# Will this change to a Trainium2 kernel pass its check?

The kernel runs 3 model parts in a row (gemma1b, dsv2, olmo1) on the 8 cores of one Trainium2 chip. It is written with Tile and Bass and kept as a source tree under src/, which a build step joins into one file. The check builds it, runs it in the instruction-level simulator with the race detector on, and compares the outputs with a reference. The source before the change passes.

## The change

~~~diff
--- a/src/common/arena.py
+++ b/src/common/arena.py
@@ -1,7 +1,7 @@
 from types import SimpleNamespace
 from concourse import mybir
 BF16, F32 = mybir.dt.bfloat16, mybir.dt.float32
-CONST, WORK, WEIGHT, END = 0, 8192, 62272, 212800
+CONST, WORK, WEIGHT, END = 0, 7936, 62016, 212800
 class Arena:
     def __init__(self, nc, stack):
         self.nc = nc
--- a/src/common/setup.py
+++ b/src/common/setup.py
@@ -4,7 +4,7 @@
 from src.common.consts import ALU, EPS, FAR, GAINS, LATER, ROWS
 from src.common import tables
 I32 = mybir.dt.int32
-AT = WEIGHT + 136320
+AT = WEIGHT + 138496
 TEMPS = {
     "grow": (AT, [128, 128], BF16),
     "key1": (AT + 256, [128, 8, 48], I32),
--- a/src/dsv2/ffn.py
+++ b/src/dsv2/ffn.py
@@ -3,14 +3,15 @@
 from src.dsv2.config import FIRST, HIDDEN_ROWS, OWN, TILES
 TILES_ROWS = list(enumerate(HIDDEN_ROWS))
 def prepare(env, m):
-    env.nc.gpsimd.memset(m.gu[:, 16 * 1368 :], 0.0)
+    for t in (m.gate, m.up):
+        env.nc.gpsimd.memset(t[:, 16 * 684 :], 0.0)
 def prepare_lower(env, m):
     env.nc.gpsimd.memset(m.down[:, 5, :], 0.0)
 def _lift(nc, s, m, banks, tiles, hid, a, z, tick=None):
     return ffn.lift(
         nc, s, banks, tiles, TILES,
-        lambda i, k: m.gu[:, 1368 * k + 128 * i : 1368 * k + 128 * i + 128],
-        lambda i, k: m.gu[:, 1368 * k + 684 + 128 * i : 1368 * k + 684 + 128 * i + 128],
+        lambda i, k: m.gate[:, 684 * k + 128 * i : 684 * k + 128 * i + 128],
+        lambda i, k: m.up[:, 684 * k + 128 * i : 684 * k + 128 * i + 128],
         lambda k: m.hall2[:, :, k, a:z],
         ACT.Silu, lambda i: m.act[:, i, :], lambda i: hid[: HIDDEN_ROWS[i], i, :], 8 * (z - a), tick,
     )
@@ -23,7 +24,7 @@
     )
 def first(env, m):
     nc, b = env.nc, env.banks
-    with env.lanes.section("dsv2.ffn", [m.hall2, m.gu, m.down, m.act, m.hida, m.hidb, m.parta, *b[:7]]) as s:
+    with env.lanes.section("dsv2.ffn", [m.hall2, m.gate, m.up, m.down, m.act, m.hida, m.hidb, m.parta, *b[:7]]) as s:
         nc.gpsimd.memset(m.hida[:, 5, :], 0.0)
         clear = s.pool.up(nc.gpsimd.memset(m.hidb[:, 5, :], 0.0))
         nc.vector.wait_ge(s.pool.sem, clear)
@@ -32,7 +33,7 @@
         _lower(nc, s, m, b[3:7], range(TILES), m.hida, m.parta, ready, 8 * FIRST)
 def lift_piece(env, m, first, last):
     nc, b = env.nc, env.banks
-    with env.lanes.section("dsv2.lift", [m.hall2, m.gu, m.act, m.hidb, *b[5 : 5 + min(3, last - first)]]) as s:
+    with env.lanes.section("dsv2.lift", [m.hall2, m.gate, m.up, m.act, m.hidb, *b[5 : 5 + min(3, last - first)]]) as s:
         _lift(nc, s, m, b[5:8], TILES_ROWS[first:last], m.hidb, FIRST, OWN)
 def lower_piece(env, m, first, last):
     nc, b = env.nc, env.banks
--- a/src/dsv2/layer.py
+++ b/src/dsv2/layer.py
@@ -11,8 +11,8 @@
         q = m.wq[:].rearrange("p k (h e) -> p k h e", h=2)[:, :, :, 128:192]
         s.pool.up(nc.gpsimd.tensor_copy(m.wqr[:].rearrange("p k (h e) -> p k h e", h=2), q))
 def lift_loads(env, m):
-    both = m.gu[:, : 16 * 1368].rearrange("p (k n) -> p k n", k=16)
-    return [[(m.gu, rows(env, "w_gate"), both[:, :, 0:684]), (m.gu, rows(env, "w_up"), both[:, :, 684:1368])]]
+    body = lambda t: t[:, : 16 * 684].rearrange("p (k n) -> p k n", k=16)
+    return [[(m.gate, rows(env, "w_gate"), body(m.gate))], columns(m.up, rows(env, "w_up"), 2, body(m.up))]
 def lower_loads(env, m):
     down = env.ins["dsv2_w_down"]
     body = down[:640, :].rearrange("(k p) n -> p k n", p=128)
--- a/src/dsv2/plan.py
+++ b/src/dsv2/plan.py
@@ -1,14 +1,15 @@
 from src.common.arena import BF16, F32, WEIGHT as W, WORK as A
 TABLE = {
-    "wkv": (W + 93312, [128, 16, 576], BF16),
-    "wq": (W + 111744, [128, 16, 384], BF16),
-    "lift": (W + 124032, [128, 4, 512], BF16),
-    "wo": (W + 128128, [128, 2, 2048], BF16),
-    "gu": (W, [128, 21984], BF16),
-    "down": (W + 43968, [128, 6, 2048], BF16),
-    "wqr": (W + 144512, [128, 16, 128], BF16),
+    "wkv": (W + 69312, [128, 16, 576], BF16),
+    "wq": (W + 87744, [128, 16, 384], BF16),
+    "wqr": (W + 100032, [128, 16, 128], BF16),
+    "lift": (W + 104128, [128, 4, 512], BF16),
+    "wo": (W + 108224, [128, 2, 2048], BF16),
+    "gate": (W + 116416, [128, 11040], BF16),
+    "up": (W, [128, 11040], BF16),
+    "down": (W + 22080, [128, 6, 2048], BF16),
     "wkr": (A + 25152, [128, 16, 128], BF16),
-    "hall": (W + 136320, [128, 8, 16, 32], BF16),
+    "hall": (W + 138496, [128, 8, 16, 32], BF16),
     "xg": (A + 13280, [128, 16, 32], F32),
     "sq": (A + 15328, [128, 16, 32], BF16),
     "lv": (A + 13280, [128, 4, 256], BF16),
@@ -25,11 +26,11 @@
     "kr": (A + 35040, [128, 2, 256], BF16),
     "v": (A + 36064, [128, 2, 256], BF16),
     "t": (A + 47008, [128, 2, 256], F32),
-    "sm": (W + 144512, [128, 4, 256], F32),
+    "sm": (W + 146688, [128, 4, 256], F32),
     "st": (A + 53888, [128, 16], F32),
-    "p": (W + 136320, [128, 4, 256], F32),
-    "pn": (W + 140416, [128, 4, 256], BF16),
-    "pt": (W + 142464, [128, 2, 2, 256], BF16),
+    "p": (W + 138496, [128, 4, 256], F32),
+    "pn": (W + 142592, [128, 4, 256], BF16),
+    "pt": (W + 144640, [128, 2, 2, 256], BF16),
     "part": (A + 37088, [128, 8, 16, 32], BF16),
     "sums": (A + 22848, [128, 8, 16, 32], BF16),
     "x1": (A + 32480, [128, 16, 32], F32),
--- a/src/gemma1b/plan.py
+++ b/src/gemma1b/plan.py
@@ -4,9 +4,9 @@
     "wv": (W + 4608, [128, 9, 256], BF16),
     "wq": (W + 9216, [128, 9, 256], BF16),
     "wo": (W + 13824, [128, 2, 1152], BF16),
-    "gate": (W + 46080, [128, 9, 864], BF16),
-    "up": (W + 61632, [128, 9, 864], BF16),
-    "down": (W + 77184, [128, 7, 1152], BF16),
+    "gate": (W + 22080, [128, 9, 864], BF16),
+    "up": (W + 37632, [128, 9, 864], BF16),
+    "down": (W + 53184, [128, 7, 1152], BF16),
     "xo": (A, [128, 1152], BF16),
     "xt": (A + 2304, [128, 9, 48], F32),
     "sq": (A + 4032, [128, 9, 48], BF16),
--- a/src/olmo1/layer.py
+++ b/src/olmo1/layer.py
@@ -1,10 +1,11 @@
 def loads(env, m):
     rows = lambda name: env.ins["olmo1_" + name].rearrange("(k p) n -> p k n", p=128)
     cache = lambda name: env.ins["olmo1_" + name].rearrange("b h s e -> s (b h) e")
+    wo = rows("w_o")
     return [[load] for load in (
         (m.k, cache("k_past")),
         (m.wq, rows("w_q")), (m.wk, rows("w_k")), (m.wv, rows("w_v")),
         (m.v, cache("v_past")),
-        (m.wo, rows("w_o")),
+        (m.wo0, wo[:, 0:8, :]), (m.wo1, wo[:, 8:16, :]),
     )]
 
--- a/src/olmo1/output.py
+++ b/src/olmo1/output.py
@@ -3,10 +3,10 @@
 from src.olmo1.config import SEQS
 def project(env, m):
     nc, lanes, c, b = env.nc, env.lanes, env.c, env.banks
-    with lanes.section("olmo.project", [m.mixall, m.wo, m.y, b[6]]) as s:
+    with lanes.section("olmo.project", [m.mixall, m.wo0, m.wo1, m.y, b[6]]) as s:
         for r in range(8):
             for h in range(2):
-                last = nc.tensor.matmul(b[6][:SEQS, :256], m.mixall[:, r, h, :], m.wo[:, 2 * r + h, :], start=r + h == 0, stop=r + h == 8)
+                last = nc.tensor.matmul(b[6][:SEQS, :256], m.mixall[:, r, h, :], (m.wo0, m.wo1)[r // 4][:, 2 * (r % 4) + h, :], start=r + h == 0, stop=r + h == 8)
         full = s.pe.up(last)
         nc.vector.wait_ge(s.pe.sem, full)
         s.dve.up(nc.vector.tensor_copy(m.y[:SEQS, :], b[6][:SEQS, :256]))
--- a/src/olmo1/plan.py
+++ b/src/olmo1/plan.py
@@ -1,11 +1,12 @@
 from src.common.arena import BF16, F32, WEIGHT as W, WORK as A
 TABLE = {
-    "k": (W + 68544, [128, 96, 128], BF16),
-    "v": (W + 93120, [128, 96, 128], BF16),
-    "wq": (W + 117696, [128, 16, 256], BF16),
-    "wk": (W + 125888, [128, 16, 256], BF16),
-    "wv": (W + 134080, [128, 16, 256], BF16),
-    "wo": (W + 142272, [128, 16, 256], BF16),
+    "k": (W + 71232, [128, 96, 128], BF16),
+    "v": (W + 46656, [128, 96, 128], BF16),
+    "wq": (W + 95808, [128, 16, 256], BF16),
+    "wk": (W + 104000, [128, 16, 256], BF16),
+    "wv": (W + 138496, [128, 16, 256], BF16),
+    "wo0": (W + 112192, [128, 8, 256], BF16),
+    "wo1": (W + 146688, [128, 8, 256], BF16),
     "mean": (A + 11520, [128, 6], F32),
     "cen": (A + 11552, [128, 16, 6], F32),
     "cg": (A + 11936, [128, 16, 6], F32),
--- a/src/schedule.py
+++ b/src/schedule.py
@@ -42,27 +42,12 @@
     t = setup.place(nc, env.arena)
     with tc.manual_schedule():
         gemma_attention(env, g, t)
-        g_ffn.lift(env, g)
-        env.stream.gate()
-        env.stream.run(g_layer.lower_loads(env, g))
-        more = d_layer.attention_loads(env, d)
-        env.stream.run(more[:3])
-        g_ffn.lower(env, g)
-        d_ffn.prepare(env, d)
-        dsv2_attention(env, d, g, more[3:])
-        with Round(tc, [d.sums[:], d.hall2[:]]) as r:
-            r.scatter(0, d.part[:])
-            g_fold.run(env, g, second=True)
-            d_attn_out.run(env, d)
-            env.stream.gate()
-            env.stream.run(d_layer.lower_loads(env, d)[1:])
-            r.gather(1, d.h[:])
-            env.stream.run(o_layer.loads(env, o)[:1])
-            o_cache.run(env, o)
-        store0 = g_output.run(env, g, outs[0])
+        more = gemma_ffn(env, g, d)
+        dsv2_attention(env, d, g, more)
+        store0 = dsv2_out(env, d, g, o, outs)
         d_ffn.first(env, d)
         env.stream.gate()
-        env.stream.run(o_layer.loads(env, o)[1:])
+        env.stream.run(o_layer.loads(env, o)[2:])
         y1, store1 = tail(env, d, o, outs)
         o_output.clear(env, o)
         on_rank0(tc, lambda: (store0(), o_output.residual(env, o, y1), store1()))
@@ -70,34 +55,42 @@
 def gemma_attention(env, g, t):
     nc, tc = env.nc, env.tc
     setup.load_first(nc, env.ins, env.c, t)
-    setup.load_rest(nc, env.ins, env.c, t)
     pid = nc.sync.partition_id()
     g_entry.load(nc, env.ins, g, pid)
     setup.load_own(nc, env.ins, env.c, t, pid)
     env.stream.run(g_layer.attention_loads(env, g))
     nc.scalar.preload_act_table_set(LOG_EXP)
-    setup.fill_first(nc, env.lanes, env.arena, env.c, t)
-    g_entry.run(env, g)
     with Round(tc, [g.hq[:], g.kvall[:], g.ysums[:], g.hall[:]]) as r:
+        setup.fill_first(nc, env.lanes, env.arena, env.c, t)
+        g_entry.run(env, g)
         r.scatter(0, g.hmine[:])
         g_keys.run(env, g)
         r.gather(1, g.kvo[:])
+        setup.load_rest(nc, env.ins, env.c, t)
+        setup.mask(nc, env.lanes, env.c, t)
         g_queries.run(env, g)
-        setup.mask(nc, env.lanes, env.c, t)
+        env.stream.gate()
+        env.stream.run(g_layer.lift_loads(env, g))
         g_scores.run(env, g)
-        env.stream.gate()
-        more = g_layer.lift_loads(env, g)
-        env.stream.run(more[:2])
         g_mix.run(env, g)
         r.scatter(2, g.yhead[:])
         g_attn_out.run(env, g)
         env.stream.gate()
-        env.stream.run(more[2:])
+        env.stream.run(g_layer.lower_loads(env, g))
         r.gather(3, g.h2[:])
         setup.fill_rest(nc, env.lanes, env.arena, env.c, t)
+def gemma_ffn(env, g, d):
+    g_ffn.lift(env, g)
+    env.stream.gate()
+    env.stream.run(d_layer.attention_loads(env, d))
+    d_ffn.prepare(env, d)
+    first, *more = d_layer.lift_loads(env, d)
+    env.stream.batch(*first)
+    g_ffn.lower(env, g)
+    return more
 def dsv2_attention(env, d, g, more):
     nc, tc = env.nc, env.tc
-    with Round(tc, [g.sumsa[:], d.hall[:], d.latall[:], g.sumsb[:]]) as r:
+    with Round(tc, [g.sumsa[:], d.hall[:], d.latall[:]]) as r:
         r.scatter(0, g.parta[:])
         d_layer.pack(env, d)
         nc.scalar.preload_act_table_set(GELU)
@@ -113,16 +106,26 @@
         nc.scalar.preload_act_table_set(GELU)
         g_ffn.lift_piece(env, g, 4, 7)
         nc.scalar.preload_act_table_set(LOG_EXP)
-        g_ffn.lower_piece(env, g, 0, 9)
-        r.scatter(3, g.partb[:])
         d_queries.run(env, d)
         env.stream.gate()
-        env.stream.run(d_layer.lift_loads(env, d))
         d_ffn.prepare_lower(env, d)
-        env.stream.run(d_layer.lower_loads(env, d)[:1])
+        env.stream.run(d_layer.lower_loads(env, d))
         d_keys.run(env, d)
     d_scores.run(env, d)
     d_mix.run(env, d)
+def dsv2_out(env, d, g, o, outs):
+    with Round(env.tc, [d.sums[:], d.hall2[:], g.sumsb[:]]) as r:
+        r.scatter(0, d.part[:])
+        env.stream.run(o_layer.loads(env, o)[:1])
+        g_ffn.lower_piece(env, g, 0, 9)
+        r.scatter(2, g.partb[:])
+        d_attn_out.run(env, d)
+        env.stream.gate()
+        env.stream.run(o_layer.loads(env, o)[1:2])
+        r.gather(1, d.h[:])
+        o_cache.run(env, o, 0, 48)
+        g_fold.run(env, g, second=True)
+    return g_output.run(env, g, outs[0])
 def tail(env, d, o, outs):
     nc, tc = env.nc, env.tc
     with Round(tc, [d.sumsa[:], o.hall[:], o.mixall[:], d.sumsb[:]]) as r:
@@ -137,13 +140,13 @@
         d_ffn.lift_piece(env, d, 2, 6)
         nc.scalar.preload_act_table_set(LOG_EXP)
         o_token.run(env, o)
-        d_ffn.lower_piece(env, d, 0, 4)
+        o_cache.run(env, o, 48, 96)
+        d_ffn.lower_piece(env, d, 0, 16)
+        r.scatter(3, d.partb[:])
         o_scores.run(env, o)
         o_mix.run(env, o)
         r.gather(2, o.mix[:])
-        d_ffn.lower_piece(env, d, 4, 16)
-        r.scatter(3, d.partb[:])
+        d_fold.run(env, d, second=True)
         o_output.project(env, o)
-        d_fold.run(env, d, second=True)
     return d_output.run(env, d, outs[1])
 
~~~

## Review

The diff moves the dsv2 tiles wkv, wq, wqr, lift, wo, down, hall, sm, p, pn and pt in src/dsv2/plan.py, splits gu into gate and up, and moves lower_piece of gemma past the dsv2 scores. Which offsets and shapes do the rest of the table in src/dsv2/plan.py give?

~~~text
$ cat -n src/dsv2/plan.py | sed -n '1,60p'
1	from src.common.arena import BF16, F32, WEIGHT as W, WORK as A
2	TABLE = {
3	    "wkv": (W + 93312, [128, 16, 576], BF16),
4	    "wq": (W + 111744, [128, 16, 384], BF16),
5	    "lift": (W + 124032, [128, 4, 512], BF16),
6	    "wo": (W + 128128, [128, 2, 2048], BF16),
7	    "gu": (W, [128, 21984], BF16),
8	    "down": (W + 43968, [128, 6, 2048], BF16),
9	    "wqr": (W + 144512, [128, 16, 128], BF16),
10	    "wkr": (A + 25152, [128, 16, 128], BF16),
11	    "hall": (W + 136320, [128, 8, 16, 32], BF16),
12	    "xg": (A + 13280, [128, 16, 32], F32),
13	    "sq": (A + 15328, [128, 16, 32], BF16),
14	    "lv": (A + 13280, [128, 4, 256], BF16),
15	    "h": (A + 16352, [128, 16, 32], BF16),
16	    "rs": (A + 17376, [128, 32], F32),
17	    "lat": (A + 17504, [128, 5, 32], BF16),
18	    "latg": (A + 17824, [128, 4, 32], F32),
19	    "lsq": (A + 18336, [128, 4, 32], BF16),
20	    "lrs": (A + 18592, [128, 32], F32),
21	    "mix": (A + 18720, [128, 2, 256], BF16),
22	    "latall": (A + 29920, [128, 8, 5, 32], BF16),
23	    "q": (A + 32480, [128, 3, 256], BF16),
24	    "kn": (A + 34016, [128, 2, 256], BF16),
25	    "kr": (A + 35040, [128, 2, 256], BF16),
26	    "v": (A + 36064, [128, 2, 256], BF16),
27	    "t": (A + 47008, [128, 2, 256], F32),
28	    "sm": (W + 144512, [128, 4, 256], F32),
29	    "st": (A + 53888, [128, 16], F32),
30	    "p": (W + 136320, [128, 4, 256], F32),
31	    "pn": (W + 140416, [128, 4, 256], BF16),
32	    "pt": (W + 142464, [128, 2, 2, 256], BF16),
33	    "part": (A + 37088, [128, 8, 16, 32], BF16),
34	    "sums": (A + 22848, [128, 8, 16, 32], BF16),
35	    "x1": (A + 32480, [128, 16, 32], F32),
36	    "hall2": (A + 3328, [128, 8, 16, 32], BF16),
37	    "act": (A + 34560, [128, 3, 208], F32),
38	    "hida": (A + 19744, [128, 6, 48], BF16),
39	    "hidb": (A + 20736, [128, 6, 208], BF16),
40	    "parta": (A + 23232, [128, 8, 16, 6], BF16),
41	    "sumsa": (A + 24768, [128, 8, 16, 6], BF16),
42	    "partb": (A + 37920, [128, 8, 16, 26], BF16),
43	    "sumsb": (A + 44576, [128, 8, 16, 26], BF16),
44	    "y1t": (A + 51232, [128, 16, 32], BF16),
45	    "nat": (A + 26304, [128, 2048], BF16),
46	}
~~~

The diff shows three moved gemma weights, gate, up and down, in src/gemma1b/plan.py, and a later run of g_ffn.lower_piece and g_fold in src/schedule.py. Which offsets do the other gemma tiles in src/gemma1b/plan.py have, partb, sumsb and the hidden tiles among them?

~~~text
$ cat -n src/gemma1b/plan.py | sed -n '1,60p'
1	from src.common.arena import BF16, F32, WEIGHT as W, WORK as A
2	TABLE = {
3	    "wk": (W, [128, 9, 256], BF16),
4	    "wv": (W + 4608, [128, 9, 256], BF16),
5	    "wq": (W + 9216, [128, 9, 256], BF16),
6	    "wo": (W + 13824, [128, 2, 1152], BF16),
7	    "gate": (W + 46080, [128, 9, 864], BF16),
8	    "up": (W + 61632, [128, 9, 864], BF16),
9	    "down": (W + 77184, [128, 7, 1152], BF16),
10	    "xo": (A, [128, 1152], BF16),
11	    "xt": (A + 2304, [128, 9, 48], F32),
12	    "sq": (A + 4032, [128, 9, 48], BF16),
13	    "xg": (A + 4896, [128, 9, 48], F32),
14	    "rs": (A + 49600, [128, 48], F32),
15	    "kprod": (A + 6624, [128, 4, 48], F32),
16	    "ksq": (A + 7392, [128, 2, 48], BF16),
17	    "krs": (A + 7584, [128, 48], F32),
18	    "kvo": (A + 7776, [128, 4, 48], BF16),
19	    "kvall": (A + 8160, [128, 8, 4, 48], BF16),
20	    "hmine": (A + 11232, [128, 8, 9, 24], BF16),
21	    "hq": (A + 39712, [128, 8, 9, 24], BF16),
22	    "vt": (A + 47008, [128, 2, 384], BF16),
23	    "v": (A + 43168, [128, 3, 256], BF16),
24	    "qprod": (A + 15168, [128, 4, 192], F32),
25	    "qsq": (A + 18240, [128, 2, 192], BF16),
26	    "qrs": (A + 19008, [128, 192], F32),
27	    "qt": (A + 19776, [128, 2, 192], BF16),
28	    "sm": (A + 20544, [128, 2, 384], F32),
29	    "p": (A + 23616, [128, 2, 384], F32),
30	    "pn": (A + 26688, [128, 2, 384], BF16),
31	    "pt": (A + 28224, [128, 3, 192], BF16),
32	    "st": (A + 29376, [128, 16], F32),
33	    "mix": (A + 29440, [128, 2, 192], BF16),
34	    "yhead": (A + 15168, [128, 8, 9, 24], BF16),
35	    "ysums": (A + 49792, [128, 8, 9, 24], BF16),
36	    "t": (A + 30208, [128, 9, 48], F32),
37	    "h2": (A + 31936, [128, 9, 48], BF16),
38	    "x1": (A + 45280, [128, 9, 48], F32),
39	    "hall": (A + 32800, [128, 8, 9, 48], BF16),
40	    "act": (A, [128, 3, 256], F32),
41	    "hida": (A + 3072, [128, 7, 256], BF16),
42	    "hidb": (A + 39712, [128, 7, 128], BF16),
43	    "parta": (A + 6912, [128, 8, 9, 32], BF16),
44	    "partb": (A + 41504, [128, 8, 9, 16], BF16),
45	    "sumsa": (A + 20544, [128, 8, 9, 32], BF16),
46	    "sumsb": (A + 49792, [128, 8, 9, 16], BF16),
47	    "fold": (A + 11520, [128, 9, 32], F32),
48	    "fsq": (A + 12672, [128, 9, 32], BF16),
49	    "nat": (A + 47008, [128, 1152], BF16),
50	}
~~~

The two tables show an overlap: dsv2 part covers A+37088 to A+45280, gemma hidb covers A+39712 to A+41504 and gemma partb A+41504 to A+43808. The diff runs g_ffn.lower_piece after d_mix.run. How does the arena file from the diff place such tiles?

~~~text
$ cat -n src/common/arena.py | sed -n '1,60p'
1	from types import SimpleNamespace
2	from concourse import mybir
3	BF16, F32 = mybir.dt.bfloat16, mybir.dt.float32
4	CONST, WORK, WEIGHT, END = 0, 8192, 62272, 212800
5	class Arena:
6	    def __init__(self, nc, stack):
7	        self.nc = nc
8	        self.base = -(-nc.sbuf_base // 64) * 64
9	        self.slab = stack.enter_context(nc.sbuf_tensor("arena", [128, END // 4], F32, align_bytes=64))
10	        assert nc.sbuf_base - self.base >= END, (nc.sbuf_base, self.base)
11	        self.banks = [stack.enter_context(nc.psum_tensor(f"bank{i}", [128, 512], F32)) for i in range(8)]
12	    def lay(self, prefix, table):
13	        out = {}
14	        for name, (at, shape, dtype) in table.items():
15	            size = 2 if dtype == BF16 else 4
16	            for n in shape[1:]:
17	                size *= n
18	            assert at % 32 == 0 and at + size <= END, (prefix, name, at, size)
19	            out[name] = self.nc.alloc_sbuf_tensor_at(f"{prefix}_{name}", shape, dtype, offset=self.base + at)
20	        return SimpleNamespace(**out)
21	def half(bank):
22	    return bank[:, :].bitcast(BF16)
~~~

The tables place dsv2 part over gemma hidb and partb, by the offsets of src/dsv2/plan.py line 33 and src/gemma1b/plan.py lines 42 and 44. Which lines of src name part, hidb or partb, and so which code writes dsv2 part before lower_piece reads gemma hidb?

~~~text
$ grep -rnE '\bm\.(part|hidb|partb)\b|\b[gd]\.(part|hidb|partb)\b' src
src/gemma1b/ffn.py:33:    with lanes.section("gemma.lift", [m.hall, m.gate, m.up, m.act, m.hidb, *b[: min(3, last - first)]]) as s:
src/gemma1b/ffn.py:34:        _lift(nc, s, m, b[0:3], TILES_ROWS[first:last], m.hidb, FIRST, OWN)
src/gemma1b/ffn.py:37:    with lanes.section("gemma.lower", [m.hidb, m.down, m.partb, *b[3 : 3 + min(3, last - first)]]) as s:
src/gemma1b/ffn.py:38:        _lower(nc, s, m, b[3:6], range(first, last), m.hidb, m.partb, (), 8 * (OWN - FIRST))
src/schedule.py:54:            r.scatter(0, d.part[:])
src/schedule.py:117:        r.scatter(3, g.partb[:])
src/schedule.py:145:        r.scatter(3, d.partb[:])
src/dsv2/mix.py:5:    with lanes.section("dsv2.mix", [m.v, m.pt, m.mix, m.wo, m.part, *b[:6]]) as s:
src/dsv2/mix.py:18:            lambda n: m.part[:, :, n, :], 256, lambda bank: bank.rearrange("p (c t) -> p c t", c=8),
src/dsv2/ffn.py:26:    with env.lanes.section("dsv2.ffn", [m.hall2, m.gu, m.down, m.act, m.hida, m.hidb, m.parta, *b[:7]]) as s:
src/dsv2/ffn.py:28:        clear = s.pool.up(nc.gpsimd.memset(m.hidb[:, 5, :], 0.0))
src/dsv2/ffn.py:35:    with env.lanes.section("dsv2.lift", [m.hall2, m.gu, m.act, m.hidb, *b[5 : 5 + min(3, last - first)]]) as s:
src/dsv2/ffn.py:36:        _lift(nc, s, m, b[5:8], TILES_ROWS[first:last], m.hidb, FIRST, OWN)
src/dsv2/ffn.py:39:    with env.lanes.section("dsv2.lower", [m.hidb, m.down, m.partb, *b[5 : 5 + min(3, last - first)]]) as s:
src/dsv2/ffn.py:40:        _lower(nc, s, m, b[5:8], range(first, last), m.hidb, m.partb, (), 8 * (OWN - FIRST))
~~~

The arena file places every tile at a fixed offset with no exclusive claim (line 19), and the grep gives dsv2 part as a member of the section dsv2.mix at src/dsv2/mix.py line 5. Which instructions there write part?

~~~text
$ cat -n src/dsv2/mix.py | sed -n '1,30p'
1	from src.common import ffn
2	from src.dsv2.config import TILES
3	def run(env, m):
4	    nc, lanes, c, b = env.nc, env.lanes, env.c, env.banks
5	    with lanes.section("dsv2.mix", [m.v, m.pt, m.mix, m.wo, m.part, *b[:6]]) as s:
6	        pe, dve = s.pe, s.dve
7	        ready = []
8	        for h in range(2):
9	            for k in range(2):
10	                last = nc.tensor.matmul(b[h][:, :256], m.v[:, k, 128 * h : 128 * h + 128], m.pt[:, h, k, :], start=k == 0, stop=k == 1)
11	            full = pe.up(last)
12	            nc.vector.wait_ge(pe.sem, full)
13	            ready.append(dve.up(nc.vector.tensor_copy(m.mix[:, h, :], b[h][:, :256])))
14	        ffn.lower(
15	            nc, s, b[2:6], range(TILES), 2,
16	            lambda n, k: m.wo[:, k, 128 * n : 128 * n + 128],
17	            lambda k: m.mix[:, k, :], ready,
18	            lambda n: m.part[:, :, n, :], 256, lambda bank: bank.rearrange("p (c t) -> p c t", c=8),
19	        )
~~~

The grep gives gemma hidb at src/gemma1b/ffn.py lines 33, 34, 37 and 38, the lift that fills it and the lower that reads it. Which instructions of lower_piece read hidb, and does anything there refill it first?

~~~text
$ cat -n src/gemma1b/ffn.py | sed -n '1,45p'
1	from src.common import ffn
2	from src.common.consts import ACT, GELU, LOG_EXP
3	from src.gemma1b.config import FIRST, HIDDEN_TILES, OWN, TILES
4	TILES_ROWS = [(i, rows) for i, (_, rows) in enumerate(HIDDEN_TILES)]
5	AT = [at for at, _ in HIDDEN_TILES]
6	ROWS = [rows for _, rows in HIDDEN_TILES]
7	def _lift(nc, s, m, banks, tiles, hid, a, z, tick=None):
8	    return ffn.lift(
9	        nc, s, banks, tiles, TILES,
10	        lambda i, k: m.gate[:, k, AT[i] : AT[i] + ROWS[i]],
11	        lambda i, k: m.up[:, k, AT[i] : AT[i] + ROWS[i]],
12	        lambda k: m.hall[:, :, k, a:z],
13	        ACT.Gelu_apprx_tanh, lambda i: m.act[:, i, :], lambda i: hid[: ROWS[i], i, :], 8 * (z - a), tick,
14	    )
15	def _lower(nc, s, m, banks, outs, hid, part, ready, columns):
16	    ffn.lower(
17	        nc, s, banks, outs, len(ROWS),
18	        lambda n, k: m.down[: ROWS[k], k, 128 * n : 128 * n + 128],
19	        lambda k: hid[: ROWS[k], k, :], ready,
20	        lambda n: part[:, :, n, :], columns, lambda bank: bank.rearrange("p (c t) -> p c t", c=8),
21	    )
22	def lift(env, m):
23	    nc, lanes, b = env.nc, env.lanes, env.banks
24	    with lanes.section("gemma.lift", [m.hall, m.gate, m.up, m.act, m.hida, *b[:3]]) as s:
25	        _lift(nc, s, m, b[0:3], TILES_ROWS, m.hida, 0, FIRST, env.stream.tick)
26	        nc.scalar.preload_act_table_set(LOG_EXP)
27	def lower(env, m):
28	    nc, lanes, b = env.nc, env.lanes, env.banks
29	    with lanes.section("gemma.lower", [m.hida, m.down, m.parta, *b[3:7]]) as s:
30	        _lower(nc, s, m, b[3:7], range(TILES), m.hida, m.parta, (), 8 * FIRST)
31	def lift_piece(env, m, first, last):
32	    nc, lanes, b = env.nc, env.lanes, env.banks
33	    with lanes.section("gemma.lift", [m.hall, m.gate, m.up, m.act, m.hidb, *b[: min(3, last - first)]]) as s:
34	        _lift(nc, s, m, b[0:3], TILES_ROWS[first:last], m.hidb, FIRST, OWN)
35	def lower_piece(env, m, first, last):
36	    nc, lanes, b = env.nc, env.lanes, env.banks
37	    with lanes.section("gemma.lower", [m.hidb, m.down, m.partb, *b[3 : 3 + min(3, last - first)]]) as s:
38	        _lower(nc, s, m, b[3:6], range(first, last), m.hidb, m.partb, (), 8 * (OWN - FIRST))
~~~

Gemma partb at A+41504 lies in the bytes of dsv2 part, and the diff puts lower_piece and r.scatter(2, g.partb[:]) after r.scatter(0, d.part[:]) in one Round. Where in src are Round, scatter and section defined?

~~~text
$ grep -rnE 'class |def (section|scatter|gather|lower|lift|wide|project|batch|run|gate)\b' src/common
src/common/arena.py:5:class Arena:
src/common/stream.py:1:class Stream:
src/common/stream.py:10:    def gate(self):
src/common/stream.py:12:    def batch(self, *loads):
src/common/stream.py:22:    def run(self, batches):
src/common/order.py:2:class Line:
src/common/order.py:9:class Section:
src/common/order.py:29:class Lanes:
src/common/order.py:34:    def section(self, name, uses):
src/common/env.py:5:class Env:
src/common/ffn.py:2:def lift(nc, s, banks, tiles, depth, gate, up, moving, act_fn, act, hidden, columns, tick=None):
src/common/ffn.py:22:def lower(nc, s, banks, outs, depth, down, hidden, ready, out, columns, view):
src/common/exchange.py:4:class Round:
src/common/exchange.py:16:    def gather(self, i, mine, pattern="R p n t -> S p R n t"):
src/common/exchange.py:18:    def scatter(self, i, mine, pattern="R p S n t -> S p R n t"):
~~~

The mix writes part over range(TILES) at src/dsv2/mix.py lines 14 to 18, and lower_piece reads hidb at src/gemma1b/ffn.py line 19 with no refill in lines 35 to 38. The grep gives Line, Section and Lanes in src/common/order.py. Does a section order by tile name or by bytes?

~~~text
$ cat -n src/common/order.py | sed -n '1,60p'
1	ENGINES = ("pe", "act", "dve", "pool")
2	class Line:
3	    def __init__(self, sem):
4	        self.sem, self.n = sem, 0
5	    def up(self, ins):
6	        ins.then_inc(self.sem, 1)
7	        self.n += 1
8	        return self.n
9	class Section:
10	    def __init__(self, tc, name, sems, uses):
11	        self.tc, self.name, self.uses, self.done = tc, name, list(uses), {}
12	        self.lines = {e: Line(sems[e]) for e in ENGINES}
13	        self.early = set()
14	    def __enter__(self):
15	        self.pe, self.act, self.dve, self.pool = (self.lines[e] for e in ENGINES)
16	        self.ctx = self.tc.tile_critical(name=self.name, done=self.done)
17	        self.ctx.__enter__()
18	        return self
19	    def free(self, line, count, *tensors):
20	        self.done.setdefault((line.sem, count), []).extend(t[:] for t in tensors)
21	        self.early |= {id(t) for t in tensors}
22	    def __exit__(self, *exc):
23	        if exc[0] is None:
24	            last = [t[:] for t in self.uses if id(t) not in self.early]
25	            for line in self.lines.values():
26	                if line.n:
27	                    self.done.setdefault((line.sem, line.n), []).extend(last)
28	        return self.ctx.__exit__(*exc)
29	class Lanes:
30	    RING = 4
31	    def __init__(self, tc):
32	        self.tc, self.turn = tc, 0
33	        self.sets = [{e: tc.alloc_semaphore(f"lane_{e}{i}") for e in ENGINES} for i in range(self.RING)]
34	    def section(self, name, uses):
35	        sems = self.sets[self.turn % self.RING]
36	        self.turn += 1
37	        return Section(self.tc, name, sems, uses)
~~~

The grep gives Round, gather and scatter at src/common/exchange.py lines 4, 16 and 18. The diff issues r.scatter(0, d.part[:]) before lower_piece writes gemma partb into the same bytes. What in Round orders the transfer of part against later writes?

~~~text
$ cat -n src/common/exchange.py | sed -n '1,60p'
1	from concourse import mybir
2	from concourse.libnrt import get_dma_mask_from_physical, logical_to_physical_core_id, PhysicalAddress
3	CHIP = [list(range(8))]
4	class Round:
5	    def __init__(self, tc, into):
6	        self.tc, self.into = tc, into
7	    def __enter__(self):
8	        self.ctx = self.tc.collective(replica_groups=CHIP, shared_outs=self.into, sems=len(self.into))
9	        self.cc = self.ctx.__enter__()
10	        return self
11	    def __exit__(self, *exc):
12	        return self.ctx.__exit__(*exc)
13	    def _send(self, i, mine, **how):
14	        count = self.cc.remote_dma_broadcast_einops(self.into[i], mine, remote_sem=self.cc.sems[i], **how)
15	        self.cc.wait_inc(self.cc.sems[i], count, acquire=[self.into[i]])
16	    def gather(self, i, mine, pattern="R p n t -> S p R n t"):
17	        self._send(i, mine, repeat=pattern)
18	    def scatter(self, i, mine, pattern="R p S n t -> S p R n t"):
19	        self._send(i, mine, rearrange=pattern)
20	def _route(arm, rank):
21	    phys = logical_to_physical_core_id(arm.logical - arm.logical % 8 + rank, arm.node_id_4)
22	    to = PhysicalAddress.from_phys(phys, node_id=arm.node_id_4)
23	    return to.pnc, to.rid, get_dma_mask_from_physical(int(arm) % 128, phys)
24	def to_rank0(tc, every, mine):
25	    nc = tc.nc
26	    nc.sync.dma_start(every[0], mine)
27	    with tc.collective(replica_groups=CHIP, shared_outs=[every[:]], sems=1, stream="rows") as cc:
28	        (arrived,) = cc.sems
29	        for arm in tc.SwitchCoreId(engines=[mybir.EngineType.Pool], n=128):
30	            rank = arm.logical % 8
31	            if rank:
32	                pid, rid, mask = _route(arm, 0)
33	                cc.remote_dma(every[rank], mine, remote_sem=arrived, pid=pid, routing_id=rid, dma_engine_mask=mask)
34	            else:
35	                cc.wait_entry_barrier(synchronizes=[every[:]])
36	                phys = [logical_to_physical_core_id(arm.logical + r, arm.node_id_4) for r in range(8)]
37	                total = sum(get_dma_mask_from_physical(p, phys[0]).bit_count() for p in phys[1:])
38	                cc.wait_inc(arrived, total, acquire=[every[:]])
39	def on_rank0(tc, body):
40	    for arm in tc.SwitchCoreId(engines=[mybir.EngineType.SP], n=128):
41	        if arm.logical % 8 == 0:
42	            body()
~~~

The arena makes tiles by alloc_sbuf_tensor_at (src/common/arena.py line 19), and nothing in that file forbids two on the same bytes. Which files in lib hold the simulator's check for a read of bytes that another tensor has taken, and how is it named?

~~~text
$ grep -rnE 'alloc_sbuf_tensor_at|stale|uninit|unwritten|another tensor|overwritten|last_writer|owner' lib/concourse
(library or docs, not printed)
~~~

Section names its tiles to tc.tile_critical (src/common/order.py lines 16, 24 to 27), which shows completion marks but no byte rule; Round passes the sender to a broadcast and acquires its target alone (src/common/exchange.py lines 14, 15). The last grep's first 40 lines, 164 in all, did not name a check. What do the docs say of overlapping tensors and of reads after another tensor took the bytes?

~~~text
$ grep -rnE 'overlap|another tensor|other tensor|same bytes|taken over|uninitiali[sz]ed|stale' docs
(library or docs, not printed)
~~~

The docs search did not show the simulator's rule for such reads, but docs/trainium-docs/programming-models/02-tile.md line 154 counts tensors that alloc_sbuf_tensor_at put on shared bytes under different names as aliases, whose accesses Tile orders outside a section's body and at its edges. What does that page say about a reader of the first alias after the second was written, and about order at section edges?

~~~text
$ cat -n docs/trainium-docs/programming-models/02-tile.md | sed -n '140,200p'
(library or docs, not printed)
~~~

For aliases under different names the page has Tile order the accesses outside a section's body and at its edges (line 154), but the lines looked at held no rule that keeps an old alias's contents, so keeping to the written order does not save hidb. The open question was order, and the diff fixes it: lift_piece, d_mix.run, lower_piece. Do the bytes of dsv2 part, written over gemma hidb, stop the run at the read in lower_piece?

## Verdict

1. The change moves g_ffn.lower_piece(env, g, 0, 9) from before d_queries.run to dsv2_out, behind d_mix.run and r.scatter(0, d.part[:]).
2. Gemma hidb lies at A+39712 with 7*128*2 = 1792 bytes, to A+41504 (src/gemma1b/plan.py line 42). dsv2 part lies at A+37088 with 8*16*32*2 = 8192 bytes, to A+45280 (src/dsv2/plan.py line 33). The change leaves both offsets alone, so part covers all of hidb.
3. Before, hidb was read by lower_piece ahead of the mix, so part took dead bytes. Now g_ffn.lift_piece fills hidb, dsv2.mix passes part as the output of ffn.lower for range(TILES) (src/dsv2/mix.py lines 14 to 18), and lower_piece then uses hidb as the moving operand (src/gemma1b/ffn.py lines 19 and 35 to 38) with no refill.
4. Tiles are fixed placements (src/common/arena.py line 19). Tile orders accesses to aliases placed under different names, outside a section's body and at its edges (02-tile.md line 154); order does not restore contents. This hazard likely fires: the read meets bytes of part.
5. Gemma partb, A+41504 to A+43808, also lies in part, and its writes follow the scatter of part. Alias order likely makes them wait; this is open, since the broadcast's release was not read.
6. The weight moves, the olmo wo split and the reordered setup loads stay open, not followed to their loads. The hidb read weighs most, and the simulator likely reports it as a bad read.

Forecast: bad read.

## The check

~~~text
tile_stack_gemma1b_dsv2_olmo1.py: 49 modules, 1495 lines
E   concourse.bass_interp.WorkerFailure: Worker process crashed during simulation: 1 (exit code 1), 2 (exit code 1), 3 (exit code 1), 4 (exit code 1), 5 (exit code 1), 6 (exit code 1), 7 (exit code 1), 8 (exit code 1)
E   Worker 1 raised RuntimeError: Attempt to read data for sbuf tensor timed_kernel/gemma_hidb_151 (id: 64) accessed memory that's potentially conflicting with
E     - timed_kernel/dsv2_part_190 (debug: Some(OpDebugInfo(OpDebugInfoData { op_name: None, tensorizer_id: None, filename: Some("tile_stack_gemma1b_dsv2_olmo1.py"), lineno: Some(22), bass_funcname: Some("common_arena__Arena.lay"), kernel_name: Some("test_tile_stack_gemma1b_dsv2_olmo1:timed_kernel"), 
E    [len(self.mem_ids) = 157]
E   caused by RuntimeError: in instruction I-1662: OpDebugInfo(OpDebugInfoData { op_name: None, tensorizer_id: None, filename: Some("tile_stack_gemma1b_dsv2_olmo1.py"), lineno: Some(228), bass_funcname: Some("common_ffn__lower"), kernel_name: Some("test_tile_stack_gemma1b_dsv2_olmo1:timed_kernel"), 
E   (The other workers' errors are in this exception's `raised`, and on stderr.)
1 failed
~~~

## Finding the cause

The run stopped at instruction I-1662 in common_ffn__lower, a read of gemma_hidb in conflict with dsv2_part, as the offsets showed. One possible cure is to put hidb or part on bytes that the other does not take. In which order do src/schedule.py's sections now use the tiles from gemma_ffn to dsv2_out, the lift pieces among them?

~~~text
$ cat -n src/schedule.py | sed -n '36,115p'
36	def run(tc, ins, outs, stack):
37	    nc = tc.nc
38	    env = Env(tc, ins, stack)
39	    g = env.arena.lay("gemma", g_plan.TABLE)
40	    d = env.arena.lay("dsv2", d_plan.TABLE)
41	    o = env.arena.lay("olmo", o_plan.TABLE)
42	    t = setup.place(nc, env.arena)
43	    with tc.manual_schedule():
44	        gemma_attention(env, g, t)
45	        more = gemma_ffn(env, g, d)
46	        dsv2_attention(env, d, g, more)
47	        store0 = dsv2_out(env, d, g, o, outs)
48	        d_ffn.first(env, d)
49	        env.stream.gate()
50	        env.stream.run(o_layer.loads(env, o)[2:])
51	        y1, store1 = tail(env, d, o, outs)
52	        o_output.clear(env, o)
53	        on_rank0(tc, lambda: (store0(), o_output.residual(env, o, y1), store1()))
54	        o_output.finish(env, o, outs[2])
55	def gemma_attention(env, g, t):
56	    nc, tc = env.nc, env.tc
57	    setup.load_first(nc, env.ins, env.c, t)
58	    pid = nc.sync.partition_id()
59	    g_entry.load(nc, env.ins, g, pid)
60	    setup.load_own(nc, env.ins, env.c, t, pid)
61	    env.stream.run(g_layer.attention_loads(env, g))
62	    nc.scalar.preload_act_table_set(LOG_EXP)
63	    with Round(tc, [g.hq[:], g.kvall[:], g.ysums[:], g.hall[:]]) as r:
64	        setup.fill_first(nc, env.lanes, env.arena, env.c, t)
65	        g_entry.run(env, g)
66	        r.scatter(0, g.hmine[:])
67	        g_keys.run(env, g)
68	        r.gather(1, g.kvo[:])
69	        setup.load_rest(nc, env.ins, env.c, t)
70	        setup.mask(nc, env.lanes, env.c, t)
71	        g_queries.run(env, g)
72	        env.stream.gate()
73	        env.stream.run(g_layer.lift_loads(env, g))
74	        g_scores.run(env, g)
75	        g_mix.run(env, g)
76	        r.scatter(2, g.yhead[:])
77	        g_attn_out.run(env, g)
78	        env.stream.gate()
79	        env.stream.run(g_layer.lower_loads(env, g))
80	        r.gather(3, g.h2[:])
81	        setup.fill_rest(nc, env.lanes, env.arena, env.c, t)
82	def gemma_ffn(env, g, d):
83	    g_ffn.lift(env, g)
84	    env.stream.gate()
85	    env.stream.run(d_layer.attention_loads(env, d))
86	    d_ffn.prepare(env, d)
87	    first, *more = d_layer.lift_loads(env, d)
88	    env.stream.batch(*first)
89	    g_ffn.lower(env, g)
90	    return more
91	def dsv2_attention(env, d, g, more):
92	    nc, tc = env.nc, env.tc
93	    with Round(tc, [g.sumsa[:], d.hall[:], d.latall[:]]) as r:
94	        r.scatter(0, g.parta[:])
95	        d_layer.pack(env, d)
96	        nc.scalar.preload_act_table_set(GELU)
97	        g_ffn.lift_piece(env, g, 0, 4)
98	        nc.scalar.preload_act_table_set(LOG_EXP)
99	        g_fold.run(env, g, second=False)
100	        env.stream.gate()
101	        env.stream.run(more)
102	        d_entry.run(env, d)
103	        r.gather(1, d.h[:])
104	        d_latent.run(env, d)
105	        r.gather(2, d.lat[:])
106	        nc.scalar.preload_act_table_set(GELU)
107	        g_ffn.lift_piece(env, g, 4, 7)
108	        nc.scalar.preload_act_table_set(LOG_EXP)
109	        d_queries.run(env, d)
110	        env.stream.gate()
111	        d_ffn.prepare_lower(env, d)
112	        env.stream.run(d_layer.lower_loads(env, d))
113	        d_keys.run(env, d)
114	    d_scores.run(env, d)
115	    d_mix.run(env, d)
~~~

The error names hidb and part as the two tiles in conflict. The tail in src/schedule.py follows dsv2_out and may use part's or hidb's new bytes. In which order do lines 115 to 155 of src/schedule.py run dsv2_out and tail?

~~~text
$ cat -n src/schedule.py | sed -n '115,155p'
115	    d_mix.run(env, d)
116	def dsv2_out(env, d, g, o, outs):
117	    with Round(env.tc, [d.sums[:], d.hall2[:], g.sumsb[:]]) as r:
118	        r.scatter(0, d.part[:])
119	        env.stream.run(o_layer.loads(env, o)[:1])
120	        g_ffn.lower_piece(env, g, 0, 9)
121	        r.scatter(2, g.partb[:])
122	        d_attn_out.run(env, d)
123	        env.stream.gate()
124	        env.stream.run(o_layer.loads(env, o)[1:2])
125	        r.gather(1, d.h[:])
126	        o_cache.run(env, o, 0, 48)
127	        g_fold.run(env, g, second=True)
128	    return g_output.run(env, g, outs[0])
129	def tail(env, d, o, outs):
130	    nc, tc = env.nc, env.tc
131	    with Round(tc, [d.sumsa[:], o.hall[:], o.mixall[:], d.sumsb[:]]) as r:
132	        r.scatter(0, d.parta[:])
133	        nc.scalar.preload_act_table_set(SILU)
134	        d_ffn.lift_piece(env, d, 0, 2)
135	        nc.scalar.preload_act_table_set(LOG_EXP)
136	        d_fold.run(env, d, second=False)
137	        o_entry.run(env, o, d.y1t)
138	        r.gather(1, o.h[:])
139	        nc.scalar.preload_act_table_set(SILU)
140	        d_ffn.lift_piece(env, d, 2, 6)
141	        nc.scalar.preload_act_table_set(LOG_EXP)
142	        o_token.run(env, o)
143	        o_cache.run(env, o, 48, 96)
144	        d_ffn.lower_piece(env, d, 0, 16)
145	        r.scatter(3, d.partb[:])
146	        o_scores.run(env, o)
147	        o_mix.run(env, o)
148	        r.gather(2, o.mix[:])
149	        d_fold.run(env, d, second=True)
150	        o_output.project(env, o)
151	    return d_output.run(env, d, outs[1])
~~~

The diff keeps many olmo tiles at offsets from A in src/olmo1/plan.py, and o_cache.run(env, o, 0, 48) now runs beside lower_piece and g_fold. Which bytes of the work area do the olmo tiles take, so that a new place for hidb and partb avoids them?

~~~text
$ cat -n src/olmo1/plan.py | sed -n '1,60p'
1	from src.common.arena import BF16, F32, WEIGHT as W, WORK as A
2	TABLE = {
3	    "k": (W + 71232, [128, 96, 128], BF16),
4	    "v": (W + 46656, [128, 96, 128], BF16),
5	    "wq": (W + 95808, [128, 16, 256], BF16),
6	    "wk": (W + 104000, [128, 16, 256], BF16),
7	    "wv": (W + 138496, [128, 16, 256], BF16),
8	    "wo0": (W + 112192, [128, 8, 256], BF16),
9	    "wo1": (W + 146688, [128, 8, 256], BF16),
10	    "mean": (A + 11520, [128, 6], F32),
11	    "cen": (A + 11552, [128, 16, 6], F32),
12	    "cg": (A + 11936, [128, 16, 6], F32),
13	    "sq": (A + 12320, [128, 16, 6], BF16),
14	    "rs": (A + 12512, [128, 8], F32),
15	    "h": (A + 12544, [128, 16, 6], BF16),
16	    "hall": (A + 13280, [128, 8, 16, 6], BF16),
17	    "qk": (A + 14816, [128, 192], BF16),
18	    "turned": (A + 15200, [128, 192], F32),
19	    "qr": (A + 15968, [128, 192], BF16),
20	    "vt": (A + 16352, [128, 96], F32),
21	    "prod": (A + 16736, [128, 96], F32),
22	    "s": (A + 17120, [128, 96], F32),
23	    "st": (A + 17504, [128, 16], F32),
24	    "p": (A + 17568, [128, 128], F32),
25	    "pn": (A + 18080, [128, 128], BF16),
26	    "pt": (A + 18336, [128, 96], BF16),
27	    "new": (A + 18528, [128, 128], F32),
28	    "t": (A + 19040, [128, 96], F32),
29	    "mix": (A + 19424, [128, 2, 48], BF16),
30	    "mixall": (A + 52256, [128, 8, 2, 48], BF16),
31	    "y": (A + 11520, [128, 256], BF16),
32	    "x": (A + 30400, [128, 2048], BF16),
33	    "yall": (A + 3328, [128, 8, 256], BF16),
34	    "out": (A + 7424, [128, 2048], BF16),
35	}
~~~

Lines 97 to 120 of src/schedule.py keep hidb live from lift_piece to lower_piece, across d_mix; src/olmo1/plan.py has no work tile below A+3328. Between gemma sumsb and dsv2 st lie A+52096 to A+53888, where the tables place parts of gemma ysums and dsv2 y1t, and olmo mixall; the schedule names ysums in gemma_attention (line 63), and y1t and mixall in tail (lines 137 and 131). Which other lines of src place memory by WORK, WEIGHT, CONST or the allocator?

~~~text
$ grep -rnE 'WORK|WEIGHT|CONST|\bAT\b|alloc_sbuf_tensor|sbuf_tensor|tile_pool|\.tile\(' src
src/olmo1/plan.py:1:from src.common.arena import BF16, F32, WEIGHT as W, WORK as A
src/gemma1b/plan.py:1:from src.common.arena import BF16, F32, WEIGHT as W, WORK as A
src/gemma1b/ffn.py:5:AT = [at for at, _ in HIDDEN_TILES]
src/gemma1b/ffn.py:10:        lambda i, k: m.gate[:, k, AT[i] : AT[i] + ROWS[i]],
src/gemma1b/ffn.py:11:        lambda i, k: m.up[:, k, AT[i] : AT[i] + ROWS[i]],
src/common/arena.py:4:CONST, WORK, WEIGHT, END = 0, 7936, 62016, 212800
src/common/arena.py:9:        self.slab = stack.enter_context(nc.sbuf_tensor("arena", [128, END // 4], F32, align_bytes=64))
src/common/arena.py:19:            out[name] = self.nc.alloc_sbuf_tensor_at(f"{prefix}_{name}", shape, dtype, offset=self.base + at)
src/common/setup.py:3:from src.common.arena import BF16, F32, WEIGHT, half
src/common/setup.py:7:AT = WEIGHT + 138496
src/common/setup.py:9:    "grow": (AT, [128, 128], BF16),
src/common/setup.py:10:    "key1": (AT + 256, [128, 8, 48], I32),
src/common/setup.py:11:    "late": (AT + 8448, [128, 2, 384], F32),
src/common/setup.py:12:    "own": (AT + 3328, [128, 2, 128], BF16),
src/common/setup.py:13:    "query": (AT + 7424, [128, 2, 2, 128], BF16),
src/common/setup.py:14:    "turns": (AT + 3840, [128, 256], F32),
src/common/setup.py:15:    "grow2": (AT + 4864, [128, 128], BF16),
src/common/setup.py:16:    "key2": (AT + 5120, [128, 8, 32], I32),
src/common/setup.py:17:    "cs2": (AT + 6144, [128, 2, 2, 32], BF16),
src/common/setup.py:18:    "cs2r": (AT + 6400, [128, 2, 2, 4, 32], BF16),
src/common/consts.py:3:from src.common.arena import BF16, CONST, F32
src/common/consts.py:15:    "ident": (CONST, [128, 128], BF16),
src/common/consts.py:16:    "ones": (CONST + 256, [128, 128], BF16),
src/common/consts.py:17:    "ident32": (CONST + 512, [128, 128], F32),
src/common/consts.py:18:    "turn32": (CONST + 1024, [128, 128], BF16),
src/common/consts.py:19:    "turn64": (CONST + 1280, [128, 128], BF16),
src/common/consts.py:20:    "gain": (CONST + 1536, [128, ROWS], F32),
src/common/consts.py:21:    "mask1": (CONST + 1920, [128, 2, 384], BF16),
src/common/consts.py:22:    "mask2": (CONST + 3456, [128, 2, 256], BF16),
src/common/consts.py:23:    "cos2": (CONST + 4480, [128, 256], BF16),
src/common/consts.py:24:    "sin2": (CONST + 4992, [128, 256], BF16),
src/common/consts.py:25:    "pos": (CONST + 5504, [128, 6], F32),
src/common/consts.py:26:    "eps": (CONST + 7424, [128, 4], F32),
src/common/consts.py:27:    "ones32": (CONST + 7456, [128, 1], F32),
src/common/consts.py:28:    "cos1": (CONST + 5536, [128, 48], BF16),
src/common/consts.py:29:    "sin1": (CONST + 5632, [128, 48], BF16),
src/common/consts.py:30:    "cosq": (CONST + 5728, [128, 192], BF16),
src/common/consts.py:31:    "sinq": (CONST + 6112, [128, 192], BF16),
src/common/consts.py:32:    "y0t": (CONST + 6528, [128, 9, 48], BF16),
src/dsv2/plan.py:1:from src.common.arena import BF16, F32, WEIGHT as W, WORK as A
~~~

gemma partb, A+41504 to A+43808, would still be written in the bytes of dsv2 part while r.scatter(0, d.part[:]) may be in flight (src/schedule.py lines 118 to 121). Where does lib/concourse/tile.py say when the source of a broadcast may be written again?

~~~text
$ grep -rnE 'def remote_dma_broadcast_einops|def wait_inc|def collective\b|sent\b|source.*(reus|overwrit|written|free)|local_sem' lib/concourse/tile.py
(library or docs, not printed)
~~~

The placements found are the plans, src/common/consts.py below CONST+7936 and src/common/setup.py from WEIGHT+138496 on; the last two do not meet A+52096 to A+53888, while in the plans gemma ysums, dsv2 y1t and olmo mixall do. The lib grep pointed to the class notes on local_sem in lib/concourse/tile.py lines 632 to 677. When does a send without local_sem release its source?

~~~text
$ cat -n lib/concourse/tile.py | sed -n '596,672p'
(library or docs, not printed)
~~~

Those lines say that a send without local_sem gets one of Tile's completion semaphores, so lower_piece's write of partb, which shares bytes with part, likely waits for the scatter of part, and partb likely needs no new place. Which sections of src name st, sumsb or y1t, tiles next to or partly in A+52096 to A+53888, and which tiles does the olmo cache section use?

~~~text
$ grep -rnE 'section\(' src
src/olmo1/mix.py:5:    with lanes.section("olmo.mix", [m.v, m.pt, m.vt, m.t, m.mix, b[4], b[5]]) as s:
src/olmo1/output.py:6:    with lanes.section("olmo.project", [m.mixall, m.wo0, m.wo1, m.y, b[6]]) as s:
src/olmo1/output.py:22:    with lanes.section("olmo.finish", [m.x, m.yall, m.out]) as s:
src/olmo1/cache.py:5:    with lanes.section("olmo.cache", [m.k, c.ident, *b]) as s:
src/olmo1/scores.py:8:    with lanes.section("olmo.scores", uses) as s:
src/olmo1/token.py:6:    with lanes.section("olmo.token", uses) as s:
src/olmo1/entry.py:7:    with lanes.section("olmo.entry", uses) as s:
src/gemma1b/mix.py:5:    with env.lanes.section("gemma.mix", [m.v, m.pt, m.mix, m.wo, m.yhead, b[0], b[1], b[3], *b[4:8]]) as s:
src/gemma1b/queries.py:7:    with lanes.section("gemma.queries", uses) as s:
src/gemma1b/output.py:7:    with lanes.section("gemma.rows", [c.y0t, c.ident, m.nat, b[4], b[5]]) as s:
src/gemma1b/fold.py:10:    with lanes.section("gemma.fold", uses) as s:
src/gemma1b/ffn.py:24:    with lanes.section("gemma.lift", [m.hall, m.gate, m.up, m.act, m.hida, *b[:3]]) as s:
src/gemma1b/ffn.py:29:    with lanes.section("gemma.lower", [m.hida, m.down, m.parta, *b[3:7]]) as s:
src/gemma1b/ffn.py:33:    with lanes.section("gemma.lift", [m.hall, m.gate, m.up, m.act, m.hidb, *b[: min(3, last - first)]]) as s:
src/gemma1b/ffn.py:37:    with lanes.section("gemma.lower", [m.hidb, m.down, m.partb, *b[3 : 3 + min(3, last - first)]]) as s:
src/gemma1b/scores.py:8:    with lanes.section("gemma.scores", uses) as s:
src/gemma1b/attn_out.py:7:    with lanes.section("gemma.attn_out", uses) as s:
src/gemma1b/entry.py:10:    with lanes.section("gemma.entry", [m.xo, m.xt, m.sq, m.xg, m.rs, m.hmine, c.ident, c.ones, c.gain, c.eps, b[6], b[7]]) as s:
src/gemma1b/keys.py:7:    with lanes.section("gemma.keys", uses) as s:
src/common/order.py:34:    def section(self, name, uses):
src/common/setup.py:59:    with lanes.section("setup", uses) as s:
src/common/setup.py:81:    with lanes.section("setup.mask", [c.mask1, c.pos, t.key1, t.late]) as s:
src/common/setup.py:93:    with lanes.section("setup2", uses) as s:
src/dsv2/latent.py:7:    with lanes.section("dsv2.latent", uses) as s:
src/dsv2/mix.py:5:    with lanes.section("dsv2.mix", [m.v, m.pt, m.mix, m.wo, m.part, *b[:6]]) as s:
src/dsv2/queries.py:5:    with lanes.section("dsv2.queries", [m.hall, m.wq, m.wqr, m.q, m.t, c.turn32, c.cos2, c.sin2, *b[:4]]) as s:
src/dsv2/output.py:7:    with lanes.section("dsv2.rows", [m.y1t, c.ident, m.nat, b[4], b[5]]) as s:
src/dsv2/layer.py:8:    with env.lanes.section("dsv2.pack", [m.wq, m.wkv, m.wqr, m.wkr]) as s:
src/dsv2/fold.py:9:    with lanes.section("dsv2.fold", [sums, m.x1, m.y1t, c.ident, b[7]]) as s:
src/dsv2/ffn.py:27:    with env.lanes.section("dsv2.ffn", [m.hall2, m.gate, m.up, m.down, m.act, m.hida, m.hidb, m.parta, *b[:7]]) as s:
src/dsv2/ffn.py:36:    with env.lanes.section("dsv2.lift", [m.hall2, m.gate, m.up, m.act, m.hidb, *b[5 : 5 + min(3, last - first)]]) as s:
src/dsv2/ffn.py:40:    with env.lanes.section("dsv2.lower", [m.hidb, m.down, m.partb, *b[5 : 5 + min(3, last - first)]]) as s:
src/dsv2/scores.py:5:    with lanes.section("dsv2.scores", [m.q, m.kn, m.kr, m.sm, m.p, m.pn, m.pt, m.st, c.mask2, c.ident, *b[:6]]) as s:
src/dsv2/attn_out.py:7:    with lanes.section("dsv2.attn_out", uses) as s:
src/dsv2/entry.py:6:    with lanes.section("dsv2.entry", [c.y0t, m.sq, m.xg, m.rs, m.h, c.ones, c.gain, c.eps, b[7]]) as s:
src/dsv2/keys.py:5:    with lanes.section("dsv2.keys", [m.latall, m.lv, m.lift, m.kn, m.kr, m.v, m.t, c.turn32, c.cos2, c.sin2, *b[3:8]]) as s:
~~~

The section list shows st in dsv2.scores and y1t in dsv2.fold and dsv2.rows; sumsb and the olmo cache's work tiles do not appear there, and the cache names k, ident and banks. By the tables hidb fits A+52096 to A+53888 exactly. Does the kernel pass with hidb placed there?

The message names a read of gemma_hidb, in instruction I-1662 of common_ffn__lower, of bytes last written through dsv2_part. hidb takes 7*128*2 = 1792 bytes from A+39712 to A+41504 (src/gemma1b/plan.py line 42); part takes 8*16*32*2 = 8192 bytes from A+37088 to A+45280 (src/dsv2/plan.py line 33 before the change). lift_piece fills hidb at src/schedule.py lines 97 and 107, d_mix.run writes part at line 115, and lower_piece reads hidb at line 120. The change set it off by moving g_ffn.lower_piece(env, g, 0, 9) from dsv2_attention into dsv2_out while hidb stayed under part. Between gemma sumsb, which ends at A+49792+2304 = A+52096, and dsv2 st at A+53888 lie exactly 1792 bytes. Gemma ysums, dsv2 y1t and olmo mixall share some of them, but the schedule names ysums in gemma_attention, before the lift pieces, and y1t and mixall in tail, after lower_piece.

~~~diff
--- a/src/gemma1b/plan.py
+++ b/src/gemma1b/plan.py
@@ -39,7 +39,7 @@
     "hall": (A + 32800, [128, 8, 9, 48], BF16),
     "act": (A, [128, 3, 256], F32),
     "hida": (A + 3072, [128, 7, 256], BF16),
-    "hidb": (A + 39712, [128, 7, 128], BF16),
+    "hidb": (A + 52096, [128, 7, 128], BF16),
     "parta": (A + 6912, [128, 8, 9, 32], BF16),
     "partb": (A + 41504, [128, 8, 9, 16], BF16),
     "sumsa": (A + 20544, [128, 8, 9, 32], BF16),
~~~

The kernel likely passes: lower_piece finds hidb as lift_piece left it, and the order of the change stays. partb still shares bytes with part, but its writes come after the mix and likely wait for the scatter of part. A second fault in the unread loads would show as another message.

~~~text
tile_stack_gemma1b_dsv2_olmo1.py: 49 modules, 1495 lines
Relative error of output 0 in the simulator: 5.047e-03
Relative error of output 1 in the simulator: 6.667e-03
Relative error of output 2 in the simulator: 7.557e-03
1 passed
~~~

## Why

The change moves g_ffn.lower_piece(env, g, 0, 9) in src/schedule.py from dsv2_attention into dsv2_out, behind d_mix.run, but leaves gemma hidb at A+39712 to A+41504. dsv2 part covers A+37088 to A+45280, so src/dsv2/mix.py writes part over hidb after the lift pieces fill it and before lower_piece reads it. The check stopped in common_ffn__lower, at a read of gemma_hidb in conflict with dsv2_part. With hidb at A+52096 as the one edit, and the changed order kept, the kernel passed, which isolates hidb's place under that order as the cause. In this kernel hidb and part could share bytes while lower_piece read hidb before the mix wrote part; the read failed once it came after that write, and held again with hidb on bytes apart from part.

Read before the verdict: src/dsv2/plan.py:1-60, src/gemma1b/plan.py:1-60, src/common/arena.py:1-60, src/dsv2/mix.py:1-30, src/gemma1b/ffn.py:1-45, src/common/order.py:1-60, src/common/exchange.py:1-60, docs/trainium-docs/programming-models/02-tile.md:140-200.
